# Will this change to a Trainium2 kernel pass its check?

The kernel runs 3 model parts in a row (loftr, wavlm, wan) on the 8 cores of one Trainium2 chip. It is written with Tile and Bass and kept as a source tree under src/, which a build step joins into one file. The check builds it, runs it in the instruction-level simulator with the race detector on, and compares the outputs with a reference. The source before the change passes.

## The change

~~~diff
--- a/src/common/matmul.py
+++ b/src/common/matmul.py
@@ -13,7 +13,7 @@
                 wait(t, k)
             ins = nc.tensor.matmul(
                 bank[:, t * n : (t + 1) * n],
-                lhsT=w[:, k, (first + t) * 128 : (first + t + 1) * 128],
+                lhsT=(w(k) if callable(w) else w[:, k, :])[:, (first + t) * 128 : (first + t + 1) * 128],
                 rhs=x(k) if callable(x) else x[:, k, :],
                 start=False,
                 stop=last and k == ks[-1],
--- a/src/common/norms.py
+++ b/src/common/norms.py
@@ -26,11 +26,21 @@
     h.act.then(h.nc.scalar.activation(out, x, ACT.Ln, bias=eps, scale=scale))
     return h.act.up(h.nc.scalar.activation(out, out, ACT.Exp, bias=factor, scale=-0.5))
 def gain_and_bias(h, *, x, out, gain, bias, kt, chunks=()):
-    h.dve.wait(h.dve, h.dve.n)
+    nc, act, dve = h.nc, h.act, h.dve
+    have = dve.n
+    act.wait(dve, have)
+    dve.wait(dve, have)
     for k in range(kt):
         dst = chunks[k // 3][:, k % 3, :] if chunks else out[:, k, :]
-        ins = h.nc.vector.tensor_scalar(dst, x[:, k, :], gain[:, k : k + 1], bias[:, k : k + 1], ALU.mult, ALU.add)
+        g, b = gain[:, k : k + 1], bias[:, k : k + 1]
+        if k % 3 == 2:
+            act.up(nc.scalar.activation(dst, x[:, k, :], ACT.Identity, bias=b, scale=g))
+        else:
+            ins = nc.vector.tensor_scalar(dst, x[:, k, :], g, b, ALU.mult, ALU.add)
+        if k % 3 == 1:
+            dve.up(ins)
         if chunks and k % 3 == 2:
-            h.dve.holds(chunks[k // 3], at=h.dve.up(ins))
-    return h.dve.n if chunks else h.dve.up(ins)
+            dve.holds(chunks[k // 3], at=dve.n)
+            act.holds(chunks[k // 3], at=act.n)
+    return [(dve, dve.n), (act, act.n)]
 
--- /dev/null
+++ b/src/common/warm.py
@@ -0,0 +1,6 @@
+def warm(h, k, bank, count):
+    rhs = k["ident"][:, :].unsqueeze(1).to_broadcast([128, 4, 128])
+    for _ in range(count):
+        ins = h.nc.tensor.matmul(bank[:, :], lhsT=k["ident"][:, :], rhs=rhs, start=True, stop=True)
+    return h.pe.up(ins)
+
--- a/src/loftr/attend.py
+++ b/src/loftr/attend.py
@@ -2,8 +2,9 @@
 from src.loftr.config import HEADS, KT, N, NA, PAIRS
 ALU, ACT = mybir.AluOpType, mybir.ActivationFunctionType
 BF16 = mybir.dt.bfloat16
-def inside(h, k, t):
+def inside(h, k, t, q):
     nc, pe, dve = h.nc, h.pe, h.dve
+    pe.wait(dve, q)
     mask = k["causal"][:, :].unsqueeze(1).to_broadcast([N, 6, N])
     for part in range(2):
         bank = h.bank[4 + part]
--- a/src/loftr/close.py
+++ b/src/loftr/close.py
@@ -21,7 +21,8 @@
     return norms.gain_and_bias(h, x=t["l_n"], out=t["l_h"], gain=k["vecs"][:, G_M : G_M + KT], bias=k["vecs"][:, B_M : B_M + KT], kt=KT)
 def feed_forward(h, k, t, have):
     nc, pe, act, dve = h.nc, h.pe, h.act, h.dve
-    pe.wait(dve, have)
+    for lane, count in have:
+        pe.wait(lane, count)
     hid = []
     for part in range(2):
         bank = h.bank[6 + part]
--- a/src/loftr/front.py
+++ b/src/loftr/front.py
@@ -61,33 +61,34 @@
         x = e[rows, :].rearrange("p (k n) -> p k n", **shape)
         ins = nc.vector.scalar_tensor_tensor(out, z, 1.0, x, ALU.add, ALU.max)
     return dve.up(ins)
-def project(h, s, k, t, have):
+def _weights(h, s, name):
+    def wait(tile, kk):
+        if tile == 0 and kk in (0, KT // 2):
+            h.pe.wait(*s.at["l", name, kk // (KT // 2)])
+    return wait
+def keys_values(h, s, k, t, have):
     nc, pe, act, dve = h.nc, h.pe, h.act, h.dve
     hT = t["l_h"]
-    pe.wait(dve, have)
+    for lane, count in have:
+        pe.wait(lane, count)
     pe.wait(s.small, s.small.n)
-    def weights(name):
-        def wait(tile, kk):
-            if tile == 0 and kk in (0, KT // 2):
-                pe.wait(*s.at["l", name, kk // (KT // 2)])
-        return wait
     matmul.bias_cols(nc, h.bank[3][:, 0:480], t["l_bias"][0:6, 1, :], k["pick80"], 6, N)
-    keys = pe.up(matmul.weight_cols(nc, h.bank[3], t["l_wk"], hT, range(KT), 6, N, wait=weights("k")))
-    ins = matmul.token_rows(nc, h.bank[4:6], hT, t["l_wv"], t["l_bv"], k["ones"], KT, N, 384, wait=weights("v"))
-    vals = pe.up(ins)
-    matmul.bias_cols(nc, h.bank[6][:, 0:480], t["l_bias"][0:6, 0, :], k["pick80"], 6, N)
-    qs = pe.up(matmul.weight_cols(nc, h.bank[6], t["l_wq"], hT, range(KT), 6, N, wait=weights("q")))
+    keys = pe.up(matmul.weight_cols(nc, h.bank[3], t["l_wk"], hT, range(KT), 6, N, wait=_weights(h, s, "k")))
+    vals = pe.up(matmul.token_rows(nc, h.bank[4:6], hT, t["l_wv"], t["l_bv"], k["ones"], KT, N, 384, wait=_weights(h, s, "v")))
     kT = feature_map(h, h.bank[3], keys, t["l_e1"], [(slice(0, 128), t["l_kT"][:, :, :])])
     act.wait(pe, vals)
     for part in range(2):
         src = h.bank[4 + part][0:N, 0:384].rearrange("p (a b) -> p a b", b=64)
         ins = nc.scalar.copy(t["l_v1"][:, part * 6 : part * 6 + 6, 0:64], src)
-    v1 = act.up(ins)
-    qbd = feature_map(
+    return kT, act.up(ins)
+def queries(h, k, t):
+    nc, pe = h.nc, h.pe
+    matmul.bias_cols(nc, h.bank[6][:, 0:480], t["l_bias"][0:6, 0, :], k["pick80"], 6, N)
+    qs = pe.up(matmul.weight_cols(nc, h.bank[6], t["l_wq"], t["l_h"], range(KT), 6, N))
+    return feature_map(
         h, h.bank[6], qs, t["l_e2"],
         [(slice(0, 64), t["l_qbd"][0:64, :, 0, :]), (slice(64, 128), t["l_qbd"][64:128, :, 1, :])],
     )
-    return kT, v1, qbd
 def states(h, k, t, kT, v1):
     nc, pe, act, dve = h.nc, h.pe, h.act, h.dve
     pe.wait(dve, kT)
--- a/src/loftr/layer.py
+++ b/src/loftr/layer.py
@@ -1,4 +1,5 @@
 from src.common import consts, vectors
+from src.common.warm import warm
 from src.common.lanes import GELU, LN_EXP
 from src.loftr import attend, close, front
 def _names(t, *names):
@@ -24,24 +25,28 @@
         h.pe.wait(h.pool, picks)
         h.act.wait(h.pool, zeroed)
         h.dve.wait(h.pool, zeroed)
-        kT, v1, qbd = front.project(h, s, k, t, have)
+        kT, v1 = front.keys_values(h, s, k, t, have)
         front.states(h, k, t, kT, v1)
-        h.pe.holds(*_names(t, "xrow", "kT", "knat", "v1", "h", "wk", "wv", "wq", "bias", "bv", "vrows"), *h.bank)
+        used = [*h.bank[0:6], h.bank[7]]
+        h.pe.holds(*_names(t, "xrow", "kT", "knat", "v1", "h", "wk", "wv", "bias", "bv", "vrows"), *used)
         h.pe.holds(*(k[n] for n in ("ident", "ones", "pick80")))
-        h.dve.holds(*_names(t, "xT", "c", "sq", "rs", "n", "h", "kT", "e1", "e2", "qbd", "v1", "send"), *h.bank)
+        h.dve.holds(*_names(t, "xT", "c", "sq", "rs", "n", "h", "kT", "e1", "v1", "send"), *used)
         h.dve.holds(*(k[n] for n in ("ident", "ones", "vecs")))
-        h.act.holds(*_names(t, "c", "sq", "e1", "e2", "v1", "knat", "send"), *h.bank)
-        h.pool.holds(*(k[n] for n in ("flip", "swap", "causal", "pick80", "pick64", "earlier", "every", "percore", "cols", "table", "eye")))
+        h.act.holds(*_names(t, "c", "sq", "e1", "v1", "knat", "send", "n", "h"), k["vecs"], *used)
+        h.pool.holds(t["l_qbd"], *(k[n] for n in ("flip", "swap", "causal", "pick80", "pick64", "earlier", "every", "percore", "cols", "table", "eye")))
 def inside(h, k, t):
     with h.section("loftr_inside"):
-        attend.inside(h, k, t)
-        vectors.turn(h, k["vecs"], t["l_vrows"], 12, 24, k["ident"], h.bank[6])
-        h.pe.holds(*_names(t, "kT", "qbd", "vrows"), k["ident"], *h.bank[4:7])
-        h.dve.holds(t["l_sm"], k["causal"], k["vecs"], *h.bank[4:7])
+        attend.inside(h, k, t, front.queries(h, k, t))
+        vectors.turn(h, k["vecs"], t["l_vrows"], 12, 24, k["ident"], h.bank[7])
+        warm(h, k, h.bank[3], 4)
+        h.pe.holds(*_names(t, "kT", "qbd", "vrows", "wq", "h", "bias"), k["ident"], k["pick80"], *h.bank[3:8])
+        h.act.holds(t["l_e2"])
+        h.dve.holds(*_names(t, "sm", "e2", "qbd"), k["causal"], k["vecs"], *h.bank[4:8])
 def prefix(h, k, t):
     with h.section("loftr_prefix"):
         attend.before(h, k, t)
-        h.pe.holds(t["l_got"], k["earlier"], k["every"], *h.bank[0:2])
+        warm(h, k, h.bank[7], 10)
+        h.pe.holds(t["l_got"], k["earlier"], k["every"], k["ident"], *h.bank[0:2], h.bank[7])
         h.act.holds(t["l_pre"], h.bank[0])
         h.dve.holds(t["l_pre"], h.bank[1])
 def closing(h, k, t):
@@ -54,7 +59,7 @@
         h.pe.holds(*_names(t, "sm", "v1", "qbd", "pab", "mix", "mixT", "x1b", "sq", "h", "hid", "wo", "wup", "wdown", "bias"), *h.bank)
         h.pe.holds(*(k[n] for n in ("ident", "ones", "pick80")))
         h.dve.holds(*_names(t, "rs", "mix", "x1", "xT", "c", "sq", "n", "h", "y"), k["vecs"], *h.bank)
-        h.act.holds(*_names(t, "mixT", "x1", "x1b", "c", "sq", "hid"), *h.bank)
+        h.act.holds(*_names(t, "mixT", "x1", "x1b", "c", "sq", "hid", "n", "h"), k["vecs"], *h.bank)
 def rows_out(h, k, t):
     with h.section("loftr_rows"):
         close.token_major(h, k, t)
--- a/src/schedule.py
+++ b/src/schedule.py
@@ -35,12 +35,14 @@
     wavlm.zeros(h, k, w)
     exchange.scatter(tc, (l["l_got"][:, :], l["l_send"][:, :]), pattern=exchange.ROWS)
     loftr.inside(h, k, l)
+    with h.section("small_wavlm", [s.late]):
+        wavlm_loads.small_loads(h, s.late, nc.scalar, k, w, ins)
     loftr.prefix(h, k, l)
     exchange.scatter(tc, (l["l_pab"][:, :], l["l_pre"][:, :]), pattern=exchange.ROWS)
-    with s.block(h, "stream_wavlm", gate=l["l_pab"], small=s.late):
+    with h.section("small_wan", [s.late]):
+        wan_loads.vector_rows(h, s.late, nc.scalar, k["rows2"], ins)
+    with s.block(h, "stream_wavlm", gate=l["l_pab"]):
         loftr_front.later_loads(s, l, ins, ("mdown",))
-        wavlm_loads.small_loads(h, s.late, nc.sync, k, w, ins)
-        wan_loads.vector_rows(h, s.late, nc.sync, k["rows2"], ins)
         wavlm_loads.loads(s, w, ins)
         wan_loads.slot_columns(h, s, n, ins)
     loftr.closing(h, k, l)
@@ -49,47 +51,50 @@
     wavlm.project(h, s, k, w, l["l_y"], l["l_y"][:, :, 0:NA])
     exchange.gather(tc, (flat(w["w_kg"]), flat3(w["w_ks"])), (w["w_vg"][:, :, :], w["w_vs"][:, :]))
     loftr.rows_out(h, k, l)
+    wan.keep_warm(h, k, 14)
+    wavlm.attention(h, s, k, w, l["l_y"], l["l_y"][:, :, 0:NA])
     with s.block(h, "stream_mod", gate=w["w_vg"], small=s.late):
+        wan_loads.mem_rows(s, n, ins)
         wavlm_loads.ffn_loads(s, w, ins)
         wan_loads.mod_columns(s, n, ins, 0)
         wan_loads.mod_columns(s, n, ins, 1)
         wan_loads.late_small(h, s.late, nc.sync, n, ins)
-    wavlm.attention(h, s, k, w, l["l_y"], l["l_y"][:, :, 0:NA])
     exchange.gather(tc, *((flat(w[f"w_xg{c}"]), flat3(w[f"w_nb{c}"])) for c in range(2)))
+    wan.mem_columns(h, k, n)
     wan.modulation(h, k, n)
     exchange.gather(tc, (n["n_modg"][:, :].rearrange("p (r c) -> p r c", r=8), n["n_msend"][:, :]))
     exchange.quiet_gather(tc, y0_all[:, :, :], l["l_ynat"][:, :], "R p f -> S R p f", w["w_xg1"][:, :, :, :])
     with s.block(h, "stream_cross", gate=w["w_xg1"]):
         wan_loads.cross_columns(s, n, ins)
+        wan_loads.square(s, n, ins, "cq", range(0, 1))
     wavlm.feed_forward(h, k, w)
     exchange.scatter(tc, *((flat(w[f"w_parts{c}"]), flat(w[f"w_part{c}"])) for c in range(2)))
     wan.spread(h, k, n)
-    wan.fold(h, n, range(0, 4))
-    wan.mem_columns(h, k, n)
+    wan.fold(h, n, range(0, 6))
+    wan.cross_project(h, k, n)
     with s.block(h, "stream_o", gate=w["w_parts1"]):
-        wan_loads.square(s, n, ins, "cq", range(0, 3))
+        wan_loads.square(s, n, ins, "cq", range(1, 4))
     wavlm.finish(h, k, w)
+    exchange.quiet_gather(
+        tc, n["n_kv2g"][:, :, :, :, :].rearrange("p t a r c -> p (t a) r c"), flat(n["n_kvs2"], "p t a c -> p (t a) c"),
+        "R p j c -> S p j R c", w["w_parts1"][:, :, :, :])
     wan.input_norm(h, k, n, w)
     exchange.gather(tc, (flat(n["n_ng"]), flat3(n["n_wn"])))
-    wan.fold(h, n, range(4, 6))
-    wan.cross_project(h, k, n)
-    with s.block(h, "stream_cq", gate=n["n_ng"], small=s.late):
-        wan_loads.rope_rows(h, s.late, nc.sync, n, ins)
-        wan_loads.square(s, n, ins, "cq", range(3, 4))
-        wan_loads.square(s, n, ins, "o", range(0, 2))
+    with s.block(h, "stream_cq", gate=n["n_ng"]):
+        wan_loads.square(s, n, ins, "o", range(0, 3))
+    wan.rope_tables(h, k, n)
+    wan.keep_warm(h, k, 8)
     wan.queries_keys(h, k, n)
     exchange.gather(tc, (n["n_sg"][:, :], n["n_srow"][:, :]), pattern="R p f -> S (R p) f")
-    exchange.quiet_gather(
-        tc, n["n_kv2g"][:, :, :, :, :].rearrange("p t a r c -> p (t a) r c"), flat(n["n_kvs2"], "p t a c -> p (t a) c"),
-        "R p j c -> S p j R c", n["n_sg"][:, :])
-    wan.rope_tables(h, k, n)
     wan.values_rope(h, k, n)
+    wan.keep_warm(h, k, 6, bank=5)
     with s.block(h, "stream_co", gate=n["n_sg"]):
-        wan_loads.square(s, n, ins, "o", range(2, 4))
+        wan_loads.square(s, n, ins, "o", range(3, 4))
         wan_loads.square(s, n, ins, "co", range(0, 2))
     wan.self_attention(h, k, n)
     exchange.scatter(tc, (flat(n["n_recv"]), flat(n["n_send"])))
     wan.cross_keys(h, k, n)
+    wan.keep_warm(h, k, 8)
     wan.zeros(h, n)
     wavlm.rows_out(h, k, w)
     with s.block(h, "stream_last", gate=n["n_recv"]):
@@ -99,6 +104,7 @@
         wan_loads.feed_forward(s, n, ins)
     exchange.gather(tc, *((flat(n[f"n_hg{c}"]), flat3(n[f"n_h3{c}"])) for c in range(4)))
     exchange.quiet_gather(tc, y1_all[:, :, :], w["w_ynat"][:, :], "R p f -> S R p f", n["n_hg3"][:, :, :, :])
+    wan.keep_warm(h, k, 10)
     wan.feed_forward(h, k, n)
     exchange.scatter(tc, *((flat(n[f"n_parts{c}"]), flat(n[f"n_part{c}"])) for c in range(4)))
     y0 = outs[0]
--- a/src/wan/layer.py
+++ b/src/wan/layer.py
@@ -1,5 +1,6 @@
 from src.common import ffn
 from src.common.lanes import GELU, LN_EXP
+from src.common.warm import warm
 from src.wan import close, crosskv, mod, qkv, rope, selfatt, tokens
 from src.wan.config import B_UP, KA, KB, KT, QA, QB, UP_ROWS, UP_TILES
 def _names(t, *ns):
@@ -15,6 +16,10 @@
         mod.columns(h, k, t, h.bank[7])
         h.pe.holds(*_names(t, "wmod", "sc"), h.bank[7])
         h.dve.holds(t["n_msend"], k["vecs2"], h.bank[7])
+def keep_warm(h, k, count, bank=7):
+    with h.section("warm"):
+        warm(h, k, h.bank[bank], count)
+        h.pe.holds(k["ident"], h.bank[bank])
 def mem_columns(h, k, t):
     with h.section("wan_mem"):
         crosskv.turn_mem(h, k, t, h.bank[0:3])
@@ -41,6 +46,7 @@
 def fold(h, t, rows):
     with h.section("wan_fold"):
         mod.fold(h, t, rows)
+        h.act.holds(*_names(t, "raw", "mods", "junk32"))
         h.dve.holds(*_names(t, "raw", "mods", "wf", "junk32"))
 def rope_tables(h, k, t):
     with h.section("wan_tables"):
@@ -62,12 +68,16 @@
         h.dve.holds(*_names(t, "kq", "bslot"), k["vecs2"], *h.bank[0:6])
 def values_rope(h, k, t):
     with h.section("wan_rope"):
+        done = []
+        for i, slot in enumerate((KA, KB, QA, QB)):
+            done.append(rope.rotate(
+                h, k, t, at=qkv.AT[slot], n=qkv.WIDTH[slot], bank=h.bank[i], buffer=i % 2, free=done[i - 2] if i > 1 else 0,
+                table=512 if slot == QB else 0))
         qkv.values(h, t)
-        for i, slot in enumerate((KA, KB, QA, QB)):
-            rope.rotate(h, k, t, at=qkv.AT[slot], n=qkv.WIDTH[slot], bank=h.bank[i], have=0, table=512 if slot == QB else 0)
         h.pe.holds(*_names(t, "ng", "wf", "kq"), k["swap"], *h.bank[0:4], *h.bank[6:8])
         h.act.holds(t["n_v"], *h.bank[6:8])
-        h.dve.holds(*_names(t, "v", "kq", "cs", "t1", "t2", "rot"), *h.bank[0:4], *h.bank[6:8])
+        h.pool.holds(*_names(t, "kq", "cs", "t1"))
+        h.dve.holds(*_names(t, "v", "cs", "t1", "t2", "rot"), *h.bank[0:4], *h.bank[6:8])
 def self_attention(h, k, t):
     with h.section("wan_selfatt"):
         keys, rq = selfatt.scales(h, k, t)
@@ -87,9 +97,9 @@
         x3b = tokens.cross_output(h, k, t, cmix)
         tokens.second_norm(h, k, t, x3b)
         h.table(GELU)
-        h.pe.holds(*_names(t, "mixB", "bias", "x2b", "sq", "q2p", "k2T", "p2", "pT2", "kv2g", "cmix", "wco", "x3b"))
+        h.pe.holds(*_names(t, "mixB", "bias", "x2b", "sq", "q2p", "k2T", "p2", "pT2", "kv2g", "cmix", "wco0", "wco1", "wco2", "wco3", "x3b"))
         h.pe.holds(k["pick64"], k["ones"], k["ident"], *h.bank)
-        h.act.holds(*_names(t, "x2", "x2b", "sq", "rs", "p2", "neg", "tot", "pT2", "cmix", "x3", "x3b", "c"), *h.bank)
+        h.act.holds(*_names(t, "x2", "x2b", "sq", "rs", "p2", "neg", "tot", "pT2", "cmix", "x3", "x3b", "c", "n", "mods"), *h.bank)
         h.dve.holds(*_names(t, "mixB", "x2", "mods", "q2p", "rs", "neg", "tot", "p2", "pT2", "cmix", "x3", "c", "n"), w["w_y"], *h.bank)
 def feed_forward(h, k, t):
     with h.section("wan_ffn"):
--- a/src/wan/loads.py
+++ b/src/wan/loads.py
@@ -4,6 +4,7 @@
 def slots(me):
     return (me // 2) * 3 + (me % 2) * 2, (me // 2) * 3 + 1
 def vector_rows(h, lane, engine, rows, ins):
+    lane.holds(rows)
     def up(dst, src):
         lane.up(engine.dma_start(out=dst, in_=src), 16)
     def lines(name):
@@ -20,8 +21,9 @@
     up(rows[G_CQ : G_CQ + 12, :], lines("g_cqn"))
     up(rows[G_CK : G_CK + 12, :], lines("g_ckn"))
     up(rows[B_UP : B_UP + 5, 0:112], ins["wan_b_up"].rearrange("(n p) -> n p", p=112))
+def mem_rows(s, t, ins):
+    s.halves(("n", "mem"), t["n_mem"], ins["wan_mem"], parts=1)
 def cross_columns(s, t, ins):
-    s.halves(("n", "mem"), t["n_mem"], ins["wan_mem"], parts=1)
     for i, name in enumerate(("w_ck", "w_cv")):
         s.load(t["n_wckv"][:, :, i * 192 : i * 192 + 192], weight_view(ins["wan_" + name]), t["n_wckv"])
 def mod_columns(s, t, ins, part):
@@ -35,9 +37,8 @@
         s.load(t["n_raw"][:, :, i, :], weight_view(ins["wan_" + name])[:, :, bass.ds(first * 128, 256)], t["n_raw"])
 def square(s, t, ins, name, parts):
     src = weight_view(ins["wan_w_" + name])
-    for i in parts:
-        rows = slice(3 * i, 3 * i + 3)
-        s.load(t["n_w" + name][:, rows, :], src[:, rows, :], t["n_w" + name])
+    for q in parts:
+        s.load(t[f"n_w{name}{q}"][:, :, :], src[:, 3 * q : 3 * q + 3, :], t[f"n_w{name}{q}"])
 def feed_forward(s, t, ins):
     s.load(t["n_wup"][:, :, :], weight_view(ins["wan_w_up"]), t["n_wup"])
     s.load(t["n_wdown"][:, :, :], ins["wan_w_down"].rearrange("(k p) n -> p k n", p=112), t["n_wdown"])
@@ -46,12 +47,10 @@
         lane.up(engine.dma_start(out=t["n_bias"][:, i, :], in_=ins["wan_" + name].rearrange("(n p) -> n p", p=128)), 16)
     for i, name in enumerate(("b_ck", "b_cv")):
         lane.up(engine.dma_start(out=t["n_bckv"][0:1, i * 192 : i * 192 + 192], in_=ins["wan_" + name].unsqueeze(0)), 16)
-    lane.holds(t["n_bias"], t["n_bckv"])
-def rope_rows(h, lane, engine, t, ins):
     half = h.me(engine) % 2
     for i, name in enumerate(("cos", "sin")):
         src = ins["wan_" + name].rearrange("(a p) d -> p a d", p=128)
         lane.up(engine.dma_start(out=t["n_csn"][:, i * 6 : i * 6 + 4, :], in_=src), 16)
         lane.up(engine.dma_start(out=t["n_csn"][:, i * 6 + 4 : i * 6 + 6, :], in_=src[:, bass.ds(half * 2, 2), :]), 16)
-    lane.holds(t["n_csn"])
+    lane.holds(t["n_bias"], t["n_bckv"], t["n_csn"])
 
--- a/src/wan/mod.py
+++ b/src/wan/mod.py
@@ -49,15 +49,20 @@
     dve.then(ins)
     return dve.up(nc.vector.tensor_tensor(t["n_bslot"][:, 0:6], t["n_bslot"][:, 0:6], k["vecs2"][:, B_SLOT : B_SLOT + 6], ALU.add))
 def fold(h, t, rows):
-    nc, dve = h.nc, h.dve
-    half = h.me(nc.vector) % 2
+    nc, act, dve = h.nc, h.act, h.dve
     wf = t["n_wf"][:, :, :, :].rearrange("p k (a e) c -> p k a e c", e=2)
+    halves = [h.me(e) % 2 for e in (nc.scalar, nc.vector)]
+    done = []
     for kk in rows:
         for slot in range(2):
-            at = half * 128 if slot == 0 else (1 - half) * 128
-            top, low = (t["n_raw"][:, i, :, bass.ds(at, 128)] for i in (kk, 6 + kk))
+            at = [x * 128 if slot == 0 else (1 - x) * 128 for x in halves]
+            low = t["n_raw"][:, 6 + kk, :, bass.ds(at[0], 128)]
+            top = t["n_raw"][:, kk, :, bass.ds(at[1], 128)]
             tmp = t["n_junk32"][:, slot, :, :]
-            dve.then(nc.vector.tensor_scalar(tmp, low, t["n_mods"][:, SCALE1 + 6 + kk : SCALE1 + 7 + kk], None, ALU.mult))
-            dve.then(nc.vector.scalar_tensor_tensor(
-                wf[:, kk, :, slot, :], top, t["n_mods"][:, SCALE1 + kk : SCALE1 + kk + 1], tmp, ALU.mult, ALU.add))
+            if len(done) > 1:
+                act.wait(dve, done[-2])
+            have = act.up(nc.scalar.activation(tmp, low, ACT.Copy, scale=t["n_mods"][:, SCALE1 + 6 + kk : SCALE1 + 7 + kk]))
+            dve.wait(act, have)
+            done.append(dve.up(nc.vector.scalar_tensor_tensor(
+                wf[:, kk, :, slot, :], top, t["n_mods"][:, SCALE1 + kk : SCALE1 + kk + 1], tmp, ALU.mult, ALU.add)))
 
--- a/src/wan/plan.py
+++ b/src/wan/plan.py
@@ -1,9 +1,9 @@
 from src.common.arena import BF16, F32
 ROWS = [
     ("n_wmod", [128, 12, 1152], BF16, "W1", 36864),
-    ("n_wo", [128, 12, 1536], BF16, "W1", 0),
-    ("n_wcq", [128, 12, 1536], BF16, "W1", 36864),
-    ("n_wco", [128, 12, 1536], BF16, "W2", 0),
+    *((f"n_wo{q}", [128, 3, 1536], BF16, "W1", 9216 * q) for q in range(4)),
+    *((f"n_wcq{q}", [128, 3, 1536], BF16, "W1", 36864 + 9216 * q) for q in range(4)),
+    *((f"n_wco{q}", [128, 3, 1536], BF16, "W2", 9216 * q) for q in range(4)),
     ("n_wup", [128, 12, 560], BF16, "W1", 0),
     ("n_wdown", [112, 5, 1536], BF16, "W1", 13440),
     *((f"n_hg{c}", [128, 8, 3, 64], BF16, "W1", 36864 + 3072 * c) for c in range(4)),
@@ -32,14 +32,14 @@
     ("n_bckv", [1, 384], BF16, "CK", 8544),
     ("n_wn", [128, 6, 64], BF16, "AC", 29888),
     ("n_ng", [128, 8, 6, 64], BF16, "W2", 18432),
-    ("n_csn", [128, 12, 64], BF16, "AC", 35264),
+    ("n_csn", [128, 12, 64], BF16, "W1", 64512),
     ("n_dup", [128, 12, 128], BF16, "W2", 24576),
     ("n_cs", [128, 2, 768], BF16, "WM", 24576),
     ("n_kq", [128, 1792], BF16, "WM", 0),
     ("n_rot", [128, 1792], BF16, "WM", 3584),
     ("n_sqr", [128, 2, 512], BF16, "WM", 7168),
-    ("n_t1", [128, 512], BF16, "WM", 9216),
-    ("n_t2", [128, 512], BF16, "WM", 10240),
+    ("n_t1", [128, 2, 512], BF16, "WM", 9216),
+    ("n_t2", [128, 2, 512], BF16, "AC", 33472),
     ("n_rk", [128, 512], F32, "WM", 11264),
     ("n_p", [128, 3, 512], BF16, "WM", 13312),
     ("n_v", [128, 4, 256], BF16, "WM", 16384),
--- a/src/wan/rope.py
+++ b/src/wan/rope.py
@@ -14,15 +14,17 @@
         lane, copy = (act, nc.scalar.copy) if b else (dve, nc.vector.tensor_copy)
         lane.wait(pe, turned)
         lane.up(copy(t["n_cs"][:, b, :], view))
-def rotate(h, k, t, *, at, n, bank, have, table=0):
-    nc, pe, dve = h.nc, h.pe, h.dve
+def rotate(h, k, t, *, at, n, bank, buffer, free, table=0):
+    nc, pe, dve, pool = h.nc, h.pe, h.dve, h.pool
     x = t["n_kq"][:, at : at + n]
-    pe.wait(dve, have)
     done = pe.up(nc.tensor.matmul(bank[:, 0:n], lhsT=k["swap"][:, :], rhs=x, start=True, stop=True))
     cos, sin = (t["n_cs"][:, i, table : table + n] for i in (0, 1))
-    dve.wait(dve, dve.n)
-    nc.vector.tensor_tensor(t["n_t1"][:, 0:n], x, cos, ALU.mult)
+    t1, t2 = (t[name][:, buffer, 0:n] for name in ("n_t1", "n_t2"))
+    pool.wait(dve, free)
+    first = pool.up(nc.gpsimd.tensor_tensor(t1, x, cos, ALU.mult))
     dve.wait(pe, done)
-    dve.then(nc.vector.tensor_tensor(t["n_t2"][:, 0:n], bank[:, 0:n], sin, ALU.mult))
-    return dve.up(nc.vector.tensor_tensor(t["n_rot"][:, at : at + n], t["n_t1"][:, 0:n], t["n_t2"][:, 0:n], ALU.add))
+    dve.wait(dve, free)
+    dve.then(nc.vector.tensor_tensor(t2, bank[:, 0:n], sin, ALU.mult))
+    dve.wait(pool, first)
+    return dve.up(nc.vector.tensor_tensor(t["n_rot"][:, at : at + n], t1, t2, ALU.add))
 
--- a/src/wan/tokens.py
+++ b/src/wan/tokens.py
@@ -5,6 +5,8 @@
 ALU, ACT = mybir.AluOpType, mybir.ActivationFunctionType
 def tiles(bank, n=N):
     return bank[:, 0 : 6 * n].rearrange("p (k n) -> p k n", n=n)
+def quarters(t, name):
+    return lambda k: t[f"n_w{name}{k // 3}"][:, k % 3, :]
 def gated(h, t, *, banks, done, gate, base, out):
     nc, dve = h.nc, h.dve
     counts = []
@@ -26,9 +28,9 @@
         j, i = divmod(head, 3)
         return t["n_mixB"][:, j, :] if i == 1 else recv[:, 2 * j + i // 2, 0, :]
     done = matmul.square(
-        h, banks=h.bank[2:4], w=t["n_wo"], x=mix, bias=t["n_bias"][:, 0, :], pick=k["pick64"],
+        h, banks=h.bank[2:4], w=quarters(t, "o"), x=mix, bias=t["n_bias"][:, 0, :], pick=k["pick64"],
         ready=[lambda: pe.wait(dve, mixB), lambda: None])
-    pe.holds(t["n_wo"], t["n_recv"], at=done[1])
+    pe.holds(*(t[f"n_wo{q}"] for q in range(4)), t["n_recv"], at=done[1])
     x2 = gated(h, t, banks=h.bank[2:4], done=done, gate=GATE1, base=lambda b: y, out="n_x2")
     counts = []
     for b in range(2):
@@ -39,9 +41,9 @@
     nc, pe, act, dve = h.nc, h.pe, h.act, h.dve
     banks = h.bank[5:7]
     done = matmul.square(
-        h, banks=banks, w=t["n_wcq"], x=t["n_x2b"], bias=t["n_bias"][:, 1, :], pick=k["pick64"],
+        h, banks=banks, w=quarters(t, "cq"), x=t["n_x2b"], bias=t["n_bias"][:, 1, :], pick=k["pick64"],
         ready=halves(lambda c: pe.wait(act, c), x2b))
-    pe.holds(t["n_wcq"], at=done[1])
+    pe.holds(*(t[f"n_wcq{q}"] for q in range(4)), at=done[1])
     total = h.bank[7][:, 0:N]
     for b, bank in enumerate(banks):
         act.wait(pe, done[b])
@@ -91,7 +93,7 @@
 def cross_output(h, k, t, cmix):
     nc, pe, act, dve = h.nc, h.pe, h.act, h.dve
     done = matmul.square(
-        h, banks=h.bank[2:4], w=t["n_wco"], x=t["n_cmix"], bias=t["n_bias"][:, 2, :], pick=k["pick64"],
+        h, banks=h.bank[2:4], w=quarters(t, "co"), x=t["n_cmix"], bias=t["n_bias"][:, 2, :], pick=k["pick64"],
         ready=halves(lambda c: pe.wait(*c), cmix))
     x3b = []
     for b in range(2):
--- a/src/wavlm/attend.py
+++ b/src/wavlm/attend.py
@@ -5,10 +5,10 @@
 def window_attention(h, s, k, t):
     nc, pe, act, dve = h.nc, h.pe, h.act, h.dve
     first = (h.me(nc.tensor) // 4) * 4
-    window = h.me(nc.scalar) // 4
+    window = h.me(nc.sync) // 4
     vg = t["w_vg"][:, :, :].rearrange("p (w a b) f -> p w a b f", w=2, a=2)
     for b in range(2):
-        s.v.up(nc.scalar.dma_start(out=t["w_vn"][b * 64 : b * 64 + 64, :, :], in_=vg[:, window, :, b, :]), 16)
+        s.v.up(nc.sync.dma_start(out=t["w_vn"][b * 64 : b * 64 + 64, :, :], in_=vg[:, window, :, b, :]), 16)
     s.v.holds(t["w_vn"], t["w_vg"])
     def score(pair, out):
         nc.tensor.matmul(out, lhsT=k["flip"][:, :], rhs=t["w_pos"][:, pair, :], start=True, stop=False, skip_group_check=True)
--- a/src/wavlm/close.py
+++ b/src/wavlm/close.py
@@ -22,7 +22,8 @@
     act.wait(dve, x1)
     x1b = act.up(nc.scalar.copy(t["w_x1b"][:, :, :], t["w_x1"][:, :, :]))
     have = _norm(h, k, t, "w_x1", "w_x1b", x1b, G_A, B_A, "w_n")
-    act.wait(dve, have)
+    act.wait(*have[0])
+    act.wait(*have[1])
     for c in range(2):
         act.holds(t[f"w_nb{c}"], at=act.up(nc.scalar.copy(t[f"w_nb{c}"][:, :, :], t["w_n"][:, 3 * c : 3 * c + 3, :])))
 def finish(h, k, t):
--- a/src/wavlm/layer.py
+++ b/src/wavlm/layer.py
@@ -29,7 +29,7 @@
         h.table(GELU)
         h.pe.holds(*_names(t, "kg", "qbd", "pos", "p", "vn", "pT", "mixT", "wo", "bias", "x1b", "sq"), *used)
         h.pe.holds(*(k[n] for n in ("ident", "flip", "pick64", "ones")))
-        h.act.holds(*_names(t, "p", "pT", "neg", "sum", "mixT", "x1", "x1b", "c", "sq", "rs", "n"), *used)
+        h.act.holds(*_names(t, "p", "pT", "neg", "sum", "mixT", "x1", "x1b", "c", "sq", "rs", "n"), k["vecs2"], *used)
         h.dve.holds(*_names(t, "p", "pT", "neg", "sum", "vn", "mixT", "x1", "c", "rs", "n"), src, k["vecs2"], *used)
 def feed_forward(h, k, t):
     with h.section("wavlm_ffn"):
@@ -47,7 +47,7 @@
         close.finish(h, k, t)
         h.pe.holds(*_names(t, "parts0", "parts1", "bias", "x2b", "sq"), k["pick64"], k["ident"], k["ones"], *used)
         h.dve.holds(*_names(t, "x2", "n", "c", "rs", "y"), k["vecs2"], *used)
-        h.act.holds(*_names(t, "x2", "x2b", "c", "sq", "rs"), *used)
+        h.act.holds(*_names(t, "x2", "x2b", "c", "sq", "rs", "y"), k["vecs2"], *used)
 def rows_out(h, k, t):
     with h.section("wavlm_rows"):
         close.token_major(h, k, t)
~~~

## Review

The diff reorders src/schedule.py: fold, rope_tables, mem_columns and several streams move, and keep_warm bursts on banks 7 and 5 are added. The question for these lines: what is the original order of sections from the first exchange up to queries_keys, against which each moved tile and bank must be compared?

~~~text
$ cat -n src/schedule.py | sed -n '1,80p'
1	from src.common import consts, exchange
2	from src.common.arena import Arena, BF16
3	from src.common.lanes import Hands, Lane
4	from src.common.stream import Stream
5	from src.loftr import front as loftr_front
6	from src.loftr import layer as loftr
7	from src.loftr import plan as loftr_plan
8	from src.loftr.config import NA, NB
9	from src.wan import layer as wan
10	from src.wan import loads as wan_loads
11	from src.wan import plan as wan_plan
12	from src.wavlm import layer as wavlm
13	from src.wavlm import plan as wavlm_plan
14	from src.wavlm import qkv as wavlm_loads
15	def flat(t, pattern="p a b c -> p a (b c)"):
16	    return t[:, :, :, :].rearrange(pattern)
17	def flat3(t):
18	    return t[:, :, :].rearrange("p a b -> p (a b)")
19	def run(tc, ins, outs):
20	    nc = tc.nc
21	    arena = Arena(nc)
22	    h = Hands(tc)
23	    s = Stream(tc)
24	    s.small, s.rows, s.late, s.v = (Lane(tc, None, n) for n in ("small", "rows", "late", "v"))
25	    k = arena.plan(consts.ROWS)
26	    l, w, n = arena.plan(loftr_plan.ROWS), arena.plan(wavlm_plan.ROWS), arena.plan(wan_plan.ROWS)
27	    ins = {name: v[:] for name, v in ins.items()}
28	    ins["table"] = nc.inline_tensor(consts.table_data(), name="table_in")[:, :]
29	    ins["percore"] = nc.inline_tensor(consts.per_core_data().reshape(8 * 128, consts.PER_CORE), name="percore_in")[:, :]
30	    y0_all = nc.dram_tensor("y0_all", [8, 80, 768], BF16)
31	    y1_all = nc.dram_tensor("y1_all", [8, 64, 768], BF16)
32	    loftr.opening(h, s, k, l, ins)
33	    with s.block(h, "stream_loftr"):
34	        loftr_front.later_loads(s, l, ins, ("o", "mup"))
35	    wavlm.zeros(h, k, w)
36	    exchange.scatter(tc, (l["l_got"][:, :], l["l_send"][:, :]), pattern=exchange.ROWS)
37	    loftr.inside(h, k, l)
38	    loftr.prefix(h, k, l)
39	    exchange.scatter(tc, (l["l_pab"][:, :], l["l_pre"][:, :]), pattern=exchange.ROWS)
40	    with s.block(h, "stream_wavlm", gate=l["l_pab"], small=s.late):
41	        loftr_front.later_loads(s, l, ins, ("mdown",))
42	        wavlm_loads.small_loads(h, s.late, nc.sync, k, w, ins)
43	        wan_loads.vector_rows(h, s.late, nc.sync, k["rows2"], ins)
44	        wavlm_loads.loads(s, w, ins)
45	        wan_loads.slot_columns(h, s, n, ins)
46	    loftr.closing(h, k, l)
47	    wavlm.vector_table(h, k, w)
48	    wan.cond(h, k, n)
49	    wavlm.project(h, s, k, w, l["l_y"], l["l_y"][:, :, 0:NA])
50	    exchange.gather(tc, (flat(w["w_kg"]), flat3(w["w_ks"])), (w["w_vg"][:, :, :], w["w_vs"][:, :]))
51	    loftr.rows_out(h, k, l)
52	    with s.block(h, "stream_mod", gate=w["w_vg"], small=s.late):
53	        wavlm_loads.ffn_loads(s, w, ins)
54	        wan_loads.mod_columns(s, n, ins, 0)
55	        wan_loads.mod_columns(s, n, ins, 1)
56	        wan_loads.late_small(h, s.late, nc.sync, n, ins)
57	    wavlm.attention(h, s, k, w, l["l_y"], l["l_y"][:, :, 0:NA])
58	    exchange.gather(tc, *((flat(w[f"w_xg{c}"]), flat3(w[f"w_nb{c}"])) for c in range(2)))
59	    wan.modulation(h, k, n)
60	    exchange.gather(tc, (n["n_modg"][:, :].rearrange("p (r c) -> p r c", r=8), n["n_msend"][:, :]))
61	    exchange.quiet_gather(tc, y0_all[:, :, :], l["l_ynat"][:, :], "R p f -> S R p f", w["w_xg1"][:, :, :, :])
62	    with s.block(h, "stream_cross", gate=w["w_xg1"]):
63	        wan_loads.cross_columns(s, n, ins)
64	    wavlm.feed_forward(h, k, w)
65	    exchange.scatter(tc, *((flat(w[f"w_parts{c}"]), flat(w[f"w_part{c}"])) for c in range(2)))
66	    wan.spread(h, k, n)
67	    wan.fold(h, n, range(0, 4))
68	    wan.mem_columns(h, k, n)
69	    with s.block(h, "stream_o", gate=w["w_parts1"]):
70	        wan_loads.square(s, n, ins, "cq", range(0, 3))
71	    wavlm.finish(h, k, w)
72	    wan.input_norm(h, k, n, w)
73	    exchange.gather(tc, (flat(n["n_ng"]), flat3(n["n_wn"])))
74	    wan.fold(h, n, range(4, 6))
75	    wan.cross_project(h, k, n)
76	    with s.block(h, "stream_cq", gate=n["n_ng"], small=s.late):
77	        wan_loads.rope_rows(h, s.late, nc.sync, n, ins)
78	        wan_loads.square(s, n, ins, "cq", range(3, 4))
79	        wan_loads.square(s, n, ins, "o", range(0, 2))
80	    wan.queries_keys(h, k, n)
~~~

Lines 66 to 80 of src/schedule.py gave the old order up to queries_keys: rope_rows loaded in stream_cq, after the n_ng gather; the rest of the order lies beyond line 80. The diff changes rope.rotate in src/wan/rope.py, and n_t1, n_t2 and n_csn in src/wan/plan.py. The question here: where does each placed tile of that plan lie, and which tiles share its bytes?

~~~text
$ cat -n src/wan/plan.py | sed -n '1,76p'
1	from src.common.arena import BF16, F32
2	ROWS = [
3	    ("n_wmod", [128, 12, 1152], BF16, "W1", 36864),
4	    ("n_wo", [128, 12, 1536], BF16, "W1", 0),
5	    ("n_wcq", [128, 12, 1536], BF16, "W1", 36864),
6	    ("n_wco", [128, 12, 1536], BF16, "W2", 0),
7	    ("n_wup", [128, 12, 560], BF16, "W1", 0),
8	    ("n_wdown", [112, 5, 1536], BF16, "W1", 13440),
9	    *((f"n_hg{c}", [128, 8, 3, 64], BF16, "W1", 36864 + 3072 * c) for c in range(4)),
10	    *((f"n_part{c}", [128, 8, 3, 64], BF16, "W1", 49152 + 3072 * c) for c in range(4)),
11	    *((f"n_parts{c}", [128, 8, 3, 64], BF16, "W1", 61440 + 3072 * c) for c in range(4)),
12	    ("n_raw", [128, 12, 3, 256], BF16, "WM", 0),
13	    ("n_wckv", [128, 12, 384], BF16, "WM", 18432),
14	    ("n_wf", [128, 6, 6, 128], BF16, "WF", 0),
15	    ("n_mem", [128, 2, 1536], BF16, "W1", 18432),
16	    ("n_memT", [128, 12, 256], BF16, "W1", 24576),
17	    ("n_junk", [128, 1536], BF16, "W2", 27648),
18	    ("n_junk32", [128, 2, 3, 128], F32, "W2", 30720),
19	    ("n_kvs2", [128, 2, 2, 192], BF16, "AC", 23744),
20	    ("n_kv2g", [128, 2, 2, 8, 192], BF16, "AC", 0),
21	    ("n_k2T", [128, 12, 256], BF16, "AC", 12288),
22	    ("n_modg", [128, 72], F32, "CK", 15456),
23	    ("n_mods", [128, 72], F32, "CK", 15744),
24	    ("n_sc", [128, 12], BF16, "CK", 16032),
25	    ("n_mod0", [128, 12], BF16, "CK", 16064),
26	    ("n_bslot", [128, 8], F32, "CK", 16096),
27	    ("n_btmp", [128, 6], F32, "CK", 16320),
28	    ("n_msend", [128, 9], F32, "CK", 16160),
29	    ("n_gg", [128, 12], F32, "CK", 16224),
30	    ("n_r2", [128, 2], F32, "CK", 16288),
31	    ("n_bias", [12, 4, 128], BF16, "CK", 7264),
32	    ("n_bckv", [1, 384], BF16, "CK", 8544),
33	    ("n_wn", [128, 6, 64], BF16, "AC", 29888),
34	    ("n_ng", [128, 8, 6, 64], BF16, "W2", 18432),
35	    ("n_csn", [128, 12, 64], BF16, "AC", 35264),
36	    ("n_dup", [128, 12, 128], BF16, "W2", 24576),
37	    ("n_cs", [128, 2, 768], BF16, "WM", 24576),
38	    ("n_kq", [128, 1792], BF16, "WM", 0),
39	    ("n_rot", [128, 1792], BF16, "WM", 3584),
40	    ("n_sqr", [128, 2, 512], BF16, "WM", 7168),
41	    ("n_t1", [128, 512], BF16, "WM", 9216),
42	    ("n_t2", [128, 512], BF16, "WM", 10240),
43	    ("n_rk", [128, 512], F32, "WM", 11264),
44	    ("n_p", [128, 3, 512], BF16, "WM", 13312),
45	    ("n_v", [128, 4, 256], BF16, "WM", 16384),
46	    ("n_pT", [128, 4, 768], BF16, "WM", 18432),
47	    ("n_srow", [1, 1024], BF16, "AC", 25280),
48	    ("n_sg", [8, 1024], BF16, "AC", 31424),
49	    ("n_neg", [128, 6], F32, "AC", 23296),
50	    ("n_tot", [128, 6], F32, "AC", 23328),
51	    ("n_rq", [128, 6], F32, "AC", 23360),
52	    ("n_send", [128, 8, 2, 64], BF16, "AC", 18432),
53	    ("n_recv", [128, 8, 2, 64], BF16, "AC", 20480),
54	    ("n_mixB", [128, 4, 64], BF16, "AC", 22784),
55	    ("n_x2", [128, 12, 64], F32, "W2", 36864),
56	    ("n_x2b", [128, 12, 64], BF16, "W2", 39936),
57	    ("n_x3", [128, 12, 64], F32, "W2", 41472),
58	    ("n_x3b", [128, 12, 64], BF16, "W2", 44544),
59	    ("n_q2p", [128, 6, 4, 64], BF16, "WM", 0),
60	    ("n_p2", [128, 6, 256], BF16, "WM", 3072),
61	    ("n_pT2", [128, 12, 128], BF16, "WM", 6144),
62	    ("n_cmix", [128, 12, 64], BF16, "WM", 9216),
63	    ("n_c", [128, 12, 64], F32, "WM", 10752),
64	    ("n_sq", [128, 12, 64], BF16, "WM", 13824),
65	    ("n_n", [128, 12, 64], BF16, "WM", 15360),
66	    *((f"n_h3{c}", [128, 3, 64], BF16, "WM", 16896 + 384 * c) for c in range(4)),
67	    ("n_rs", [128, 64], F32, "AC", 22528),
68	    ("n_hid", [112, 5, 512], BF16, "WM", 18432),
69	    ("n_y", [128, 12, 64], BF16, "WM", 0),
70	    ("n_ynat", [128, 768], BF16, "WM", 3072),
71	    ("n_yall", [128, 8, 768], BF16, "AC", 0),
72	]
~~~

src/wan/plan.py and its diff answered: n_csn holds 12*64*2 = 1536 bytes, now at W1 64512, and n_wcq3 starts at 36864+3*9216 = 64512. Hazard A: stream_o loads n_wcq3 before rope_tables runs. Hazard B: n_t2 at AC 33472. Hazard C: two-buffer rotation. The question: what does rope.py, changed by the diff, read and write?

~~~text
$ cat -n src/wan/rope.py | sed -n '1,28p'
1	from concourse import mybir
2	ALU = mybir.AluOpType
3	BF16 = mybir.dt.bfloat16
4	def tables(h, k, t, banks):
5	    nc, pe, act, dve = h.nc, h.pe, h.act, h.dve
6	    out = t["n_dup"][:, :, :].rearrange("p a (i u) -> p a i u", u=2)
7	    dup = dve.up(nc.vector.tensor_copy(out, t["n_csn"][:, :, :].unsqueeze(3).to_broadcast([128, 12, 64, 2])))
8	    pe.wait(dve, dup)
9	    for b, bank in enumerate(banks):
10	        view = bank[:, 0:384].bitcast(BF16)
11	        for i in range(6):
12	            ins = nc.tensor.transpose(view[:, i * 128 : i * 128 + 128], t["n_dup"][:, b * 6 + i, :], k["ident"][:, :])
13	        turned = pe.up(ins)
14	        lane, copy = (act, nc.scalar.copy) if b else (dve, nc.vector.tensor_copy)
15	        lane.wait(pe, turned)
16	        lane.up(copy(t["n_cs"][:, b, :], view))
17	def rotate(h, k, t, *, at, n, bank, have, table=0):
18	    nc, pe, dve = h.nc, h.pe, h.dve
19	    x = t["n_kq"][:, at : at + n]
20	    pe.wait(dve, have)
21	    done = pe.up(nc.tensor.matmul(bank[:, 0:n], lhsT=k["swap"][:, :], rhs=x, start=True, stop=True))
22	    cos, sin = (t["n_cs"][:, i, table : table + n] for i in (0, 1))
23	    dve.wait(dve, dve.n)
24	    nc.vector.tensor_tensor(t["n_t1"][:, 0:n], x, cos, ALU.mult)
25	    dve.wait(pe, done)
26	    dve.then(nc.vector.tensor_tensor(t["n_t2"][:, 0:n], bank[:, 0:n], sin, ALU.mult))
27	    return dve.up(nc.vector.tensor_tensor(t["n_rot"][:, at : at + n], t["n_t1"][:, 0:n], t["n_t2"][:, 0:n], ALU.add))
~~~

The section code in src/wan/layer.py, changed by the diff, is opened. The question: which lanes hold n_csn, n_dup, n_cs, n_raw and n_junk32 in fold, rope_tables, queries_keys and values_rope?

~~~text
$ cat -n src/wan/layer.py | sed -n '1,80p'
1	from src.common import ffn
2	from src.common.lanes import GELU, LN_EXP
3	from src.wan import close, crosskv, mod, qkv, rope, selfatt, tokens
4	from src.wan.config import B_UP, KA, KB, KT, QA, QB, UP_ROWS, UP_TILES
5	def _names(t, *ns):
6	    return [t["n_" + n] for n in ns]
7	def cond(h, k, t):
8	    with h.section("wan_cond"):
9	        mod.silu(h, k, t)
10	        h.table(LN_EXP)
11	        h.act.holds(t["n_mods"], k["vecs2"])
12	        h.dve.holds(*_names(t, "sc", "mods"), k["vecs2"])
13	def modulation(h, k, t):
14	    with h.section("wan_mod"):
15	        mod.columns(h, k, t, h.bank[7])
16	        h.pe.holds(*_names(t, "wmod", "sc"), h.bank[7])
17	        h.dve.holds(t["n_msend"], k["vecs2"], h.bank[7])
18	def mem_columns(h, k, t):
19	    with h.section("wan_mem"):
20	        crosskv.turn_mem(h, k, t, h.bank[0:3])
21	        h.pe.holds(*_names(t, "mem", "memT"), k["ident"], *h.bank[0:3])
22	        h.act.holds(t["n_memT"], h.bank[1])
23	        h.dve.holds(t["n_memT"], h.bank[0], h.bank[2])
24	def cross_project(h, k, t):
25	    with h.section("wan_cross_project"):
26	        crosskv.project(h, k, t, h.bank[3:5])
27	        h.pe.holds(*_names(t, "memT", "wckv", "bckv"), k["ones"], *h.bank[3:5])
28	        h.act.holds(t["n_kvs2"], h.bank[4])
29	        h.dve.holds(t["n_kvs2"], h.bank[3])
30	def cross_keys(h, k, t):
31	    with h.section("wan_keys"):
32	        crosskv.keys(h, k, t, h.bank[0:3])
33	        h.pe.holds(t["n_kv2g"], k["ident"], *h.bank[0:3])
34	        h.act.holds(*_names(t, "kv2g", "junk", "r2", "gg", "k2T"), *h.bank[0:3])
35	        h.dve.holds(*_names(t, "kv2g", "gg", "r2", "k2T"), k["vecs2"], *h.bank[0:3])
36	def spread(h, k, t):
37	    with h.section("wan_spread"):
38	        mod.slot_bias(h, k, t, h.bank[5], mod.spread(h, t))
39	        h.pe.holds(*_names(t, "raw", "mod0"), h.bank[5])
40	        h.dve.holds(*_names(t, "mod0", "modg", "mods", "bslot", "btmp"), k["vecs2"], k["percore"], h.bank[5])
41	def fold(h, t, rows):
42	    with h.section("wan_fold"):
43	        mod.fold(h, t, rows)
44	        h.dve.holds(*_names(t, "raw", "mods", "wf", "junk32"))
45	def rope_tables(h, k, t):
46	    with h.section("wan_tables"):
47	        rope.tables(h, k, t, h.bank[4:6])
48	        h.pe.holds(t["n_dup"], k["ident"], *h.bank[4:6])
49	        h.act.holds(t["n_cs"], h.bank[5])
50	        h.dve.holds(*_names(t, "csn", "dup", "cs"), h.bank[4])
51	def input_norm(h, k, t, w):
52	    with h.section("wan_input"):
53	        close.input_norm(h, k, t, w, lambda i: None)
54	        h.pe.holds(w["w_y"], w["w_sq"], k["ones"], *h.bank[6:8])
55	        h.act.holds(w["w_c"], w["w_sq"], w["w_rs"], h.bank[7])
56	        h.dve.holds(w["w_y"], w["w_c"], w["w_rs"], t["n_wn"], *h.bank[6:8])
57	def queries_keys(h, k, t):
58	    with h.section("wan_qk"):
59	        qkv.project(h, k, t)
60	        h.pe.holds(*_names(t, "ng", "wf", "sqr"), k["cols"], *h.bank[0:6])
61	        h.act.holds(*_names(t, "sqr", "bslot"), *h.bank[0:6])
62	        h.dve.holds(*_names(t, "kq", "bslot"), k["vecs2"], *h.bank[0:6])
63	def values_rope(h, k, t):
64	    with h.section("wan_rope"):
65	        qkv.values(h, t)
66	        for i, slot in enumerate((KA, KB, QA, QB)):
67	            rope.rotate(h, k, t, at=qkv.AT[slot], n=qkv.WIDTH[slot], bank=h.bank[i], have=0, table=512 if slot == QB else 0)
68	        h.pe.holds(*_names(t, "ng", "wf", "kq"), k["swap"], *h.bank[0:4], *h.bank[6:8])
69	        h.act.holds(t["n_v"], *h.bank[6:8])
70	        h.dve.holds(*_names(t, "v", "kq", "cs", "t1", "t2", "rot"), *h.bank[0:4], *h.bank[6:8])
71	def self_attention(h, k, t):
72	    with h.section("wan_selfatt"):
73	        keys, rq = selfatt.scales(h, k, t)
74	        selfatt.attention(h, k, t, keys, rq)
75	        h.pe.holds(*_names(t, "sg", "rot", "p", "v", "pT"), k["ones"], k["ident"], *h.bank)
76	        h.act.holds(*_names(t, "rk", "rq", "p", "neg", "tot", "pT", "send", "bslot"), *h.bank)
77	        h.dve.holds(*_names(t, "rk", "rq", "rot", "p", "neg", "tot", "pT", "send", "bslot"), k["percore"], *h.bank)
78	def zeros(h, t):
79	    with h.section("wan_zeros"):
80	        h.pool.up(h.nc.gpsimd.memset(t["n_q2p"][:, :, 1:3, :], 0.0))
~~~

rope.py line 7 showed that nc.vector copies n_csn into n_dup, and layer.py line 50 holds it for dve; the changed order puts that after stream_o loads n_wcq3 at W1 64512. The question for this listing: which functions and classes in src/common place tiles, hold them and open blocks, as Arena and Stream are imported in src/schedule.py?

~~~text
$ grep -rnE '^class |def |tile\(|tile_pool|add_dep|release' src/common
src/common/arena.py:4:def region_starts():
src/common/arena.py:11:class Arena:
src/common/arena.py:12:    def __init__(self, nc):
src/common/arena.py:17:    def place(self, name, shape, dtype, region, offset=0):
src/common/arena.py:25:    def plan(self, rows):
src/common/stream.py:4:class Stream:
src/common/stream.py:5:    def __init__(self, tc):
src/common/stream.py:11:    def block(self, h, name, gate=None, small=None):
src/common/stream.py:18:    def load(self, dst, src, holds, engine=None):
src/common/stream.py:27:    def halves(self, key, dst, w, parts=2):
src/common/stream.py:33:def weight_view(w):
src/common/lanes.py:3:class Lane:
src/common/lanes.py:4:    def __init__(self, tc, engine, name):
src/common/lanes.py:6:    def up(self, ins, by=1):
src/common/lanes.py:10:    def then(self, ins):
src/common/lanes.py:13:    def wait(self, lane, count):
src/common/lanes.py:16:    def holds(self, *tensors, at=None):
src/common/lanes.py:18:class Hands:
src/common/lanes.py:19:    def __init__(self, tc):
src/common/lanes.py:29:    def me(self, engine):
src/common/lanes.py:34:    def table(self, name):
src/common/lanes.py:37:    def section(self, name, extra=()):
src/common/consts.py:26:def table_data():
src/common/consts.py:36:    same = np.tile(np.eye(16, dtype=np.float32), (8, 8))
src/common/consts.py:44:def per_core_data():
src/common/consts.py:49:def first(h, k):
src/common/consts.py:52:def selectors(h, k):
src/common/consts.py:54:    def pick(name, n):
src/common/consts.py:59:def rest(h, k):
src/common/vectors.py:3:def load_rows(lane, engine, rows, vectors):
src/common/vectors.py:7:def turn(h, cols, rows, first, count, identity, bank):
src/common/ffn.py:4:def up(h, *, x, w, bias, hid, tiles, rows, banks):
src/common/ffn.py:20:def down(h, *, hid, w, part, tiles, rows, banks, have, reuse):
src/common/ffn.py:42:def fold(h, k, *, parts, bias, banks):
src/common/matmul.py:3:def bias_cols(nc, out, bias, pick, tiles, n, first=0):
src/common/matmul.py:8:def weight_cols(nc, bank, w, x, ks, tiles, n, first=0, wait=None, last=True):
src/common/matmul.py:23:def transposes(nc, outs, ins, identity):
src/common/matmul.py:28:def token_rows(nc, banks, x, w, bias, ones, kt, n, width, wait=None):
src/common/matmul.py:38:def square(h, *, banks, w, x, bias, pick, ready, n=64):
src/common/exchange.py:3:def _sends(tc, pairs, **how):
(53 lines in all)
~~~

The listing pointed to src/common/arena.py, stream.py and lanes.py as the code deciding placement and holding. The question for lanes.py: what do holds record, and does a lane count restart at a section's start?

~~~text
$ cat -n src/common/lanes.py | sed -n '1,60p'
1	from contextlib import contextmanager
2	LN_EXP, GELU = "natural_log_exp_and_others", "gelu_apprx_tanh_and_others"
3	class Lane:
4	    def __init__(self, tc, engine, name):
5	        self.e, self.sem, self.n, self.held = engine, tc.alloc_semaphore(name), 0, []
6	    def up(self, ins, by=1):
7	        ins.then_inc(self.sem, by)
8	        self.n += by
9	        return self.n
10	    def then(self, ins):
11	        self.wait(self, self.up(ins))
12	        return self.n
13	    def wait(self, lane, count):
14	        if count:
15	            self.e.wait_ge(lane.sem, count)
16	    def holds(self, *tensors, at=None):
17	        self.held.append((at, [t[:] for t in tensors]))
18	class Hands:
19	    def __init__(self, tc):
20	        self.tc, self.nc = tc, tc.nc
21	        nc = tc.nc
22	        self.pe, self.act, self.dve, self.pool = (
23	            Lane(tc, e, n) for e, n in ((nc.tensor, "pe"), (nc.scalar, "act"), (nc.vector, "dve"), (nc.gpsimd, "pool"))
24	        )
25	        self.sp = Lane(tc, nc.sync, "sp")
26	        self.lanes = [self.pe, self.act, self.dve, self.pool, self.sp]
27	        self._me = {}
28	        self.bank = [nc.alloc_psum_tensor(f"bank{i}", [128, 512]) for i in range(8)]
29	    def me(self, engine):
30	        key = str(engine.engine)
31	        if key not in self._me:
32	            self._me[key] = engine.partition_id()
33	        return self._me[key]
34	    def table(self, name):
35	        self.nc.scalar.preload_act_table_set(name)
36	    @contextmanager
37	    def section(self, name, extra=()):
38	        done = {}
39	        lanes = [*self.lanes, *extra]
40	        for lane in lanes:
41	            lane.n, lane.held = 0, []
42	        with self.tc.tile_critical(name=name, done=done):
43	            yield
44	            for lane in lanes:
45	                assert lane.n or not lane.held, f"{name}: {lane.sem} holds tensors but never counts"
46	                if lane.n:
47	                    done[(lane.sem, lane.n)] = []
48	                for at, tensors in lane.held:
49	                    done.setdefault((lane.sem, at or lane.n), []).extend(tensors)
~~~

The listing also pointed to src/common/stream.py lines 4 to 33, and the changed order in src/schedule.py puts the load of n_wcq3 into stream_o. The question: what does Stream.load wait for before it overwrites bytes in region W1, and what does the gate of a block do?

~~~text
$ cat -n src/common/stream.py | sed -n '1,36p'
1	from contextlib import contextmanager
2	from src.common.lanes import Lane
3	RING = 12
4	class Stream:
5	    def __init__(self, tc):
6	        self.tc = tc
7	        self.ring = [Lane(tc, tc.nc.sync, f"ring{i}") for i in range(RING)]
8	        self.turn = 0
9	        self.at = {}
10	    @contextmanager
11	    def block(self, h, name, gate=None, small=None):
12	        with h.section(name, [*self.ring, *([small] if small else [])]):
13	            if gate is not None:
14	                sp = self.tc.nc.sync
15	                h.sp.up(sp.keepalive_nop([sp.lower_ap(gate[:])]))
16	                h.sp.holds(gate)
17	            yield
18	    def load(self, dst, src, holds, engine=None):
19	        lane = self.ring[self.turn % RING]
20	        self.turn += 1
21	        engine = engine or self.tc.nc.sync
22	        if lane.n:
23	            engine.wait_ge(lane.sem, lane.n)
24	        lane.up(engine.dma_start(out=dst, in_=src), 16)
25	        lane.holds(holds, at=lane.n)
26	        return lane, lane.n
27	    def halves(self, key, dst, w, parts=2):
28	        src = weight_view(w)
29	        kt = src.shape[1]
30	        for i in range(parts):
31	            rows = slice(i * kt // parts, (i + 1) * kt // parts)
32	            self.at[(*key, i)] = self.load(dst[:, rows, :], src[:, rows, :], dst)
33	def weight_view(w):
34	    return w.rearrange("(k p) n -> p k n", p=128)
~~~

The listing pointed to src/common/arena.py lines 4 to 25 for placement, on which the shared bytes of n_csn and n_wcq3 rest. The question: does Arena place each tile at a fixed region offset with overlap allowed, and where do the regions start?

~~~text
$ cat -n src/common/arena.py | sed -n '1,34p'
1	from concourse import mybir
2	BF16, F32 = mybir.dt.bfloat16, mybir.dt.float32
3	SIZES = dict(W1=73728, W2=46080, WM=27648, WF=9216, CK=16384, AC=38912)
4	def region_starts():
5	    at, out = 0, {}
6	    for name, size in SIZES.items():
7	        out[name] = at
8	        at += size
9	    return out, at
10	STARTS, TOTAL = region_starts()
11	class Arena:
12	    def __init__(self, nc):
13	        self.nc = nc
14	        self.base = -(-nc.sbuf_base // 32) * 32
15	        self.fence = nc.alloc_sbuf_tensor("arena", [128, TOTAL], mybir.dt.uint8, align_bytes=32)
16	        self.placed = {}
17	    def place(self, name, shape, dtype, region, offset=0):
18	        size = mybir.dt.size(dtype)
19	        for n in shape[1:]:
20	            size *= n
21	        assert offset % 32 == 0 and offset + size <= SIZES[region], (name, offset, size, region)
22	        t = self.nc.alloc_sbuf_tensor_at(name, list(shape), dtype, offset=self.base + STARTS[region] + offset)
23	        self.placed[name] = t
24	        return t
25	    def plan(self, rows):
26	        return {name: self.place(name, shape, dtype, region, offset) for name, shape, dtype, region, offset in rows}
~~~

lanes.py line 42 wraps each section in tile_critical with the done map; arena.py line 22 places at fixed offsets without liveness, and stream.py lines 22 to 23 wait for the ring lane. Whether Tile orders by bytes was not shown. The question: where do lib/concourse files decide overlaps, stale reads and races?

~~~text
$ grep -rnE 'def tile_critical|[Uu]ninitiali[sz]ed|[Ss]tale|another tensor|overlapping (tensor|region|bytes)|class .*Race|def .*overlap|unwritten' lib/concourse
(library or docs, not printed)
~~~

The grep pointed to tile_rust.pyi line 849 (tile_critical) and race_detector.pyi lines 41 to 52; neither line shows whether order follows bytes or handles. Hazard A stays: the same bytes at W1 64512. The question: what do docs state on tile_critical, tensors allocated at chosen offsets, and reading bytes that another tensor wrote?

~~~text
$ grep -rnE 'tile_critical|alloc_sbuf_tensor_at|other tensor|another tensor|overlap.*(address|bytes)|last wr(ote|itten)|uninitiali[sz]ed' docs
(library or docs, not printed)
~~~

The stub at tile_rust.pyi line 849, named by the grep of lib/concourse for tile_critical, is opened. The question: what does its text say of ordering a section after earlier readers and writers, by address or by tensor handle?

~~~text
$ cat -n lib/concourse/tile_rust.pyi | sed -n '845,904p'
(library or docs, not printed)
~~~

The docs grep pointed to 02-tile.md line 154: tensors that alloc_sbuf_tensor_at placed on shared bytes under different names count as aliases, and for sections with done= Tile orders, outside a section's body and at its edges, their accesses as it does overlapping accesses to a single tensor. So rope_tables likely follows the n_wcq3 load instead of racing it; for tile_critical the stub showed a signature alone. The question: does the simulator reject a read of SBUF bytes that another tensor wrote, or return them?

~~~text
$ grep -rnE 'simulator.*(SBUF|stale|overwrit|unwritten|owner|different tensor|NaN)|(SBUF|tensor).*(raises|poison|NaN).*(read|wrote)|last wrote' docs/trainium-docs/memories
(library or docs, not printed)
~~~

The memory pages did not show whether the simulator rejects an SBUF read of another tensor's bytes. Hazard A fires on the lines read; B and C remain open apart from what the diff shows. The question for this run: does the check stop on the n_csn read in rope.py line 7?

## Verdict

1. The change moves n_csn from AC 35264 to W1 64512, loads it in late_small during stream_mod, and leaves rope_tables after stream_cq. It splits n_wcq into quarters and moves the load of quarter 3 from stream_cq into stream_o, where quarters 1 and 2 were loaded before too; quarter 0 goes from stream_o to stream_cross.
2. n_csn takes 12*64*2 = 1536 bytes, W1 64512 to 66048. n_wcq3 starts at 36864+3*9216 = 64512. All bytes of n_csn are shared. n_wmod ends at 36864+12*1152*2 = 64512, so it spares them.
3. Before, src/wan/plan.py line 35 put n_csn in AC, and src/schedule.py line 77 loaded it in stream_cq.
4. Now the order is stream_mod (n_csn), stream_o (n_wcq3), then rope_tables, where src/wan/rope.py line 7 copies n_csn into n_dup. Arena.place (arena.py line 22) checks no lifetimes.
5. By 02-tile.md (critical sections with done=), accesses to tensors that alloc_sbuf_tensor_at placed on shared bytes under different names are ordered, outside a section's body and at its edges, as overlapping accesses to a single tensor would be. In the order of the source both writes precede the read: a deadlock or a data race is unlikely, but dve reads weights of n_wcq3 as cosines and sines.
6. Open: n_t2 at AC 33472, the added act holds, the warm bursts, and the pool and dve waits in rotate. None was followed to a failure. Whether the simulator rejects the read or returns wrong values was not shown; a rejected read is weighed as likelier.

Forecast: bad read.

## The check

~~~text
tile_stack_loftr_wavlm_wan.py: 37 modules, 1865 lines
E   concourse.bass_interp.WorkerFailure: Worker process crashed during simulation: 1 (exit code 1), 2 (exit code 1), 3 (exit code 1), 4 (exit code 1), 5 (exit code 1), 6 (exit code 1), 7 (exit code 1), 8 (exit code 1)
E   Worker 1 raised RuntimeError: Attempt to read data for sbuf tensor timed_kernel/n_csn_233 (id: 146) accessed memory that's potentially conflicting with
E     - timed_kernel/n_wcq3_191 (debug: Some(OpDebugInfo(OpDebugInfoData { op_name: None, tensorizer_id: None, filename: Some("tile_stack_loftr_wavlm_wan.py"), lineno: Some(25), bass_funcname: Some("common_arena__Arena.place"), kernel_name: Some("test_tile_stack_loftr_wavlm_wan:timed_kernel"), 
E    [len(self.mem_ids) = 185]
E   caused by RuntimeError: in instruction I-1850: OpDebugInfo(OpDebugInfoData { op_name: None, tensorizer_id: None, filename: Some("tile_stack_loftr_wavlm_wan.py"), lineno: Some(1132), bass_funcname: Some("wan_rope__tables"), kernel_name: Some("test_tile_stack_loftr_wavlm_wan:timed_kernel"), 
E   (The other workers' errors are in this exception's `raised`, and on stderr.)
1 failed
~~~

## Finding the cause

The run answered: the read of n_csn in rope.tables met bytes written through n_wcq3, so hazard A fired. A cure by a later load of n_wcq3 has to fit the other owners of W1 64512. The question: which tiles of which plans lie in regions W1 and W2?

~~~text
$ grep -rnE '"W1"|"W2"' src
src/wan/plan.py:3:    ("n_wmod", [128, 12, 1152], BF16, "W1", 36864),
src/wan/plan.py:4:    *((f"n_wo{q}", [128, 3, 1536], BF16, "W1", 9216 * q) for q in range(4)),
src/wan/plan.py:5:    *((f"n_wcq{q}", [128, 3, 1536], BF16, "W1", 36864 + 9216 * q) for q in range(4)),
src/wan/plan.py:6:    *((f"n_wco{q}", [128, 3, 1536], BF16, "W2", 9216 * q) for q in range(4)),
src/wan/plan.py:7:    ("n_wup", [128, 12, 560], BF16, "W1", 0),
src/wan/plan.py:8:    ("n_wdown", [112, 5, 1536], BF16, "W1", 13440),
src/wan/plan.py:9:    *((f"n_hg{c}", [128, 8, 3, 64], BF16, "W1", 36864 + 3072 * c) for c in range(4)),
src/wan/plan.py:10:    *((f"n_part{c}", [128, 8, 3, 64], BF16, "W1", 49152 + 3072 * c) for c in range(4)),
src/wan/plan.py:11:    *((f"n_parts{c}", [128, 8, 3, 64], BF16, "W1", 61440 + 3072 * c) for c in range(4)),
src/wan/plan.py:15:    ("n_mem", [128, 2, 1536], BF16, "W1", 18432),
src/wan/plan.py:16:    ("n_memT", [128, 12, 256], BF16, "W1", 24576),
src/wan/plan.py:17:    ("n_junk", [128, 1536], BF16, "W2", 27648),
src/wan/plan.py:18:    ("n_junk32", [128, 2, 3, 128], F32, "W2", 30720),
src/wan/plan.py:34:    ("n_ng", [128, 8, 6, 64], BF16, "W2", 18432),
src/wan/plan.py:35:    ("n_csn", [128, 12, 64], BF16, "W1", 64512),
src/wan/plan.py:36:    ("n_dup", [128, 12, 128], BF16, "W2", 24576),
src/wan/plan.py:55:    ("n_x2", [128, 12, 64], F32, "W2", 36864),
src/wan/plan.py:56:    ("n_x2b", [128, 12, 64], BF16, "W2", 39936),
src/wan/plan.py:57:    ("n_x3", [128, 12, 64], F32, "W2", 41472),
src/wan/plan.py:58:    ("n_x3b", [128, 12, 64], BF16, "W2", 44544),
src/wavlm/plan.py:3:    ("w_wk", [128, 6, 768], BF16, "W2", 0),
src/wavlm/plan.py:4:    ("w_wv", [128, 6, 768], BF16, "W2", 9216),
src/wavlm/plan.py:5:    ("w_wq", [128, 6, 768], BF16, "W2", 18432),
src/wavlm/plan.py:6:    ("w_wo", [128, 6, 768], BF16, "W2", 27648),
src/wavlm/plan.py:7:    ("w_wup", [128, 6, 384], BF16, "W2", 36864),
src/wavlm/plan.py:8:    ("w_wdown", [128, 3, 768], BF16, "W2", 41472),
src/wavlm/plan.py:31:    *((f"w_xg{c}", [128, 8, 3, 64], BF16, "W2", 3072 * c) for c in range(2)),
src/wavlm/plan.py:32:    *((f"w_part{c}", [128, 8, 3, 64], BF16, "W2", 6144 + 3072 * c) for c in range(2)),
src/wavlm/plan.py:33:    *((f"w_parts{c}", [128, 8, 3, 64], BF16, "W2", 12288 + 3072 * c) for c in range(2)),
src/loftr/plan.py:3:    ("l_wk", [128, 6, 768], BF16, "W1", 0),
src/loftr/plan.py:4:    ("l_wv", [128, 6, 768], BF16, "W1", 9216),
src/loftr/plan.py:5:    ("l_wq", [128, 6, 768], BF16, "W1", 18432),
src/loftr/plan.py:6:    ("l_wo", [128, 6, 768], BF16, "W1", 27648),
src/loftr/plan.py:7:    ("l_wup", [128, 6, 1536], BF16, "W1", 36864),
src/loftr/plan.py:8:    ("l_wdown", [128, 12, 768], BF16, "W1", 55296),
~~~

The changed src/schedule.py is read at the lines of the failing order, named by the first review. The question: where does cross_project stand against stream_o, rope_tables against stream_cq, and where could the load of n_wcq3 go after rope_tables and before its reader?

~~~text
$ cat -n src/schedule.py | sed -n '50,115p'
50	    wan.cond(h, k, n)
51	    wavlm.project(h, s, k, w, l["l_y"], l["l_y"][:, :, 0:NA])
52	    exchange.gather(tc, (flat(w["w_kg"]), flat3(w["w_ks"])), (w["w_vg"][:, :, :], w["w_vs"][:, :]))
53	    loftr.rows_out(h, k, l)
54	    wan.keep_warm(h, k, 14)
55	    wavlm.attention(h, s, k, w, l["l_y"], l["l_y"][:, :, 0:NA])
56	    with s.block(h, "stream_mod", gate=w["w_vg"], small=s.late):
57	        wan_loads.mem_rows(s, n, ins)
58	        wavlm_loads.ffn_loads(s, w, ins)
59	        wan_loads.mod_columns(s, n, ins, 0)
60	        wan_loads.mod_columns(s, n, ins, 1)
61	        wan_loads.late_small(h, s.late, nc.sync, n, ins)
62	    exchange.gather(tc, *((flat(w[f"w_xg{c}"]), flat3(w[f"w_nb{c}"])) for c in range(2)))
63	    wan.mem_columns(h, k, n)
64	    wan.modulation(h, k, n)
65	    exchange.gather(tc, (n["n_modg"][:, :].rearrange("p (r c) -> p r c", r=8), n["n_msend"][:, :]))
66	    exchange.quiet_gather(tc, y0_all[:, :, :], l["l_ynat"][:, :], "R p f -> S R p f", w["w_xg1"][:, :, :, :])
67	    with s.block(h, "stream_cross", gate=w["w_xg1"]):
68	        wan_loads.cross_columns(s, n, ins)
69	        wan_loads.square(s, n, ins, "cq", range(0, 1))
70	    wavlm.feed_forward(h, k, w)
71	    exchange.scatter(tc, *((flat(w[f"w_parts{c}"]), flat(w[f"w_part{c}"])) for c in range(2)))
72	    wan.spread(h, k, n)
73	    wan.fold(h, n, range(0, 6))
74	    wan.cross_project(h, k, n)
75	    with s.block(h, "stream_o", gate=w["w_parts1"]):
76	        wan_loads.square(s, n, ins, "cq", range(1, 4))
77	    wavlm.finish(h, k, w)
78	    exchange.quiet_gather(
79	        tc, n["n_kv2g"][:, :, :, :, :].rearrange("p t a r c -> p (t a) r c"), flat(n["n_kvs2"], "p t a c -> p (t a) c"),
80	        "R p j c -> S p j R c", w["w_parts1"][:, :, :, :])
81	    wan.input_norm(h, k, n, w)
82	    exchange.gather(tc, (flat(n["n_ng"]), flat3(n["n_wn"])))
83	    with s.block(h, "stream_cq", gate=n["n_ng"]):
84	        wan_loads.square(s, n, ins, "o", range(0, 3))
85	    wan.rope_tables(h, k, n)
86	    wan.keep_warm(h, k, 8)
87	    wan.queries_keys(h, k, n)
88	    exchange.gather(tc, (n["n_sg"][:, :], n["n_srow"][:, :]), pattern="R p f -> S (R p) f")
89	    wan.values_rope(h, k, n)
90	    wan.keep_warm(h, k, 6, bank=5)
91	    with s.block(h, "stream_co", gate=n["n_sg"]):
92	        wan_loads.square(s, n, ins, "o", range(3, 4))
93	        wan_loads.square(s, n, ins, "co", range(0, 2))
94	    wan.self_attention(h, k, n)
95	    exchange.scatter(tc, (flat(n["n_recv"]), flat(n["n_send"])))
96	    wan.cross_keys(h, k, n)
97	    wan.keep_warm(h, k, 8)
98	    wan.zeros(h, n)
99	    wavlm.rows_out(h, k, w)
100	    with s.block(h, "stream_last", gate=n["n_recv"]):
101	        wan_loads.square(s, n, ins, "co", range(2, 4))
102	    wan.token_stages(h, k, n, w)
103	    with s.block(h, "stream_ffn"):
104	        wan_loads.feed_forward(s, n, ins)
105	    exchange.gather(tc, *((flat(n[f"n_hg{c}"]), flat3(n[f"n_h3{c}"])) for c in range(4)))
106	    exchange.quiet_gather(tc, y1_all[:, :, :], w["w_ynat"][:, :], "R p f -> S R p f", n["n_hg3"][:, :, :, :])
107	    wan.keep_warm(h, k, 10)
108	    wan.feed_forward(h, k, n)
109	    exchange.scatter(tc, *((flat(n[f"n_parts{c}"]), flat(n[f"n_part{c}"])) for c in range(4)))
110	    y0 = outs[0]
111	    nc.scalar.dma_start(out=y0[0:512, :].rearrange("(r p) f -> r p f", p=NA), in_=y0_all[:, 0:NA, :])
112	    nc.scalar.dma_start(out=y0[512:640, :].rearrange("(r p) f -> r p f", p=NB), in_=y0_all[:, NA:, :])
113	    nc.scalar.dma_start(out=outs[1][:, :].rearrange("(r p) f -> r p f", p=NA), in_=y1_all[:, :, :])
114	    wan.finish(h, k, n)
115	    exchange.gather(tc, (n["n_yall"][:, :, :], n["n_ynat"][:, :]))
~~~

The users of the quarters are listed, because src/wan/tokens.py holds n_wcq0 to n_wcq3 in the diff. The question: which functions read n_wcq, load it through square, or touch n_csn, n_dup and n_cs?

~~~text
$ grep -rnE 'wcq|csn|n_dup|"n_cs"|"cs"|quarters|cross_queries|square\(' src
src/wan/tokens.py:8:def quarters(t, name):
src/wan/tokens.py:30:    done = matmul.square(
src/wan/tokens.py:31:        h, banks=h.bank[2:4], w=quarters(t, "o"), x=mix, bias=t["n_bias"][:, 0, :], pick=k["pick64"],
src/wan/tokens.py:43:    done = matmul.square(
src/wan/tokens.py:44:        h, banks=banks, w=quarters(t, "cq"), x=t["n_x2b"], bias=t["n_bias"][:, 1, :], pick=k["pick64"],
src/wan/tokens.py:46:    pe.holds(*(t[f"n_wcq{q}"] for q in range(4)), at=done[1])
src/wan/tokens.py:95:    done = matmul.square(
src/wan/tokens.py:96:        h, banks=h.bank[2:4], w=quarters(t, "co"), x=t["n_cmix"], bias=t["n_bias"][:, 2, :], pick=k["pick64"],
src/wan/layer.py:54:        h.pe.holds(t["n_dup"], k["ident"], *h.bank[4:6])
src/wan/layer.py:55:        h.act.holds(t["n_cs"], h.bank[5])
src/wan/layer.py:56:        h.dve.holds(*_names(t, "csn", "dup", "cs"), h.bank[4])
src/wan/layer.py:79:        h.pool.holds(*_names(t, "kq", "cs", "t1"))
src/wan/layer.py:80:        h.dve.holds(*_names(t, "v", "cs", "t1", "t2", "rot"), *h.bank[0:4], *h.bank[6:8])
src/wan/rope.py:6:    out = t["n_dup"][:, :, :].rearrange("p a (i u) -> p a i u", u=2)
src/wan/rope.py:7:    dup = dve.up(nc.vector.tensor_copy(out, t["n_csn"][:, :, :].unsqueeze(3).to_broadcast([128, 12, 64, 2])))
src/wan/rope.py:12:            ins = nc.tensor.transpose(view[:, i * 128 : i * 128 + 128], t["n_dup"][:, b * 6 + i, :], k["ident"][:, :])
src/wan/rope.py:16:        lane.up(copy(t["n_cs"][:, b, :], view))
src/wan/rope.py:21:    cos, sin = (t["n_cs"][:, i, table : table + n] for i in (0, 1))
src/wan/plan.py:5:    *((f"n_wcq{q}", [128, 3, 1536], BF16, "W1", 36864 + 9216 * q) for q in range(4)),
src/wan/plan.py:35:    ("n_csn", [128, 12, 64], BF16, "W1", 64512),
src/wan/plan.py:36:    ("n_dup", [128, 12, 128], BF16, "W2", 24576),
src/wan/plan.py:37:    ("n_cs", [128, 2, 768], BF16, "WM", 24576),
src/wan/loads.py:38:def square(s, t, ins, name, parts):
src/wan/loads.py:53:        lane.up(engine.dma_start(out=t["n_csn"][:, i * 6 : i * 6 + 4, :], in_=src), 16)
src/wan/loads.py:54:        lane.up(engine.dma_start(out=t["n_csn"][:, i * 6 + 4 : i * 6 + 6, :], in_=src[:, bass.ds(half * 2, 2), :]), 16)
src/wan/loads.py:55:    lane.holds(t["n_bias"], t["n_bckv"], t["n_csn"])
src/schedule.py:69:        wan_loads.square(s, n, ins, "cq", range(0, 1))
src/schedule.py:76:        wan_loads.square(s, n, ins, "cq", range(1, 4))
src/schedule.py:84:        wan_loads.square(s, n, ins, "o", range(0, 3))
src/schedule.py:92:        wan_loads.square(s, n, ins, "o", range(3, 4))
src/schedule.py:93:        wan_loads.square(s, n, ins, "co", range(0, 2))
src/schedule.py:101:        wan_loads.square(s, n, ins, "co", range(2, 4))
src/common/matmul.py:38:def square(h, *, banks, w, x, bias, pick, ready, n=64):
~~~

The W1 listing answered: besides n_wcq3 and n_csn, l_wdown and later n_parts1 cover W1 64512; in src/schedule.py rope_tables stands at line 85, before stream_co at line 91. Hazard B stays open: n_t2 at AC 33472 takes 2*512*2 = 2048 bytes. The question: which tiles lie in AC there?

~~~text
$ grep -rnE '"AC"' src
src/wan/plan.py:19:    ("n_kvs2", [128, 2, 2, 192], BF16, "AC", 23744),
src/wan/plan.py:20:    ("n_kv2g", [128, 2, 2, 8, 192], BF16, "AC", 0),
src/wan/plan.py:21:    ("n_k2T", [128, 12, 256], BF16, "AC", 12288),
src/wan/plan.py:33:    ("n_wn", [128, 6, 64], BF16, "AC", 29888),
src/wan/plan.py:42:    ("n_t2", [128, 2, 512], BF16, "AC", 33472),
src/wan/plan.py:47:    ("n_srow", [1, 1024], BF16, "AC", 25280),
src/wan/plan.py:48:    ("n_sg", [8, 1024], BF16, "AC", 31424),
src/wan/plan.py:49:    ("n_neg", [128, 6], F32, "AC", 23296),
src/wan/plan.py:50:    ("n_tot", [128, 6], F32, "AC", 23328),
src/wan/plan.py:51:    ("n_rq", [128, 6], F32, "AC", 23360),
src/wan/plan.py:52:    ("n_send", [128, 8, 2, 64], BF16, "AC", 18432),
src/wan/plan.py:53:    ("n_recv", [128, 8, 2, 64], BF16, "AC", 20480),
src/wan/plan.py:54:    ("n_mixB", [128, 4, 64], BF16, "AC", 22784),
src/wan/plan.py:67:    ("n_rs", [128, 64], F32, "AC", 22528),
src/wan/plan.py:71:    ("n_yall", [128, 8, 768], BF16, "AC", 0),
src/wavlm/plan.py:16:    ("w_vg", [64, 8, 768], BF16, "AC", 0),
src/wavlm/plan.py:17:    ("w_kg", [128, 8, 6, 64], BF16, "AC", 12288),
src/wavlm/plan.py:18:    ("w_ks", [128, 6, 64], BF16, "AC", 18432),
src/wavlm/plan.py:19:    ("w_neg", [128, 6], F32, "AC", 19200),
src/wavlm/plan.py:20:    ("w_sum", [128, 6], F32, "AC", 19232),
src/wavlm/plan.py:21:    ("w_x1", [128, 6, 64], F32, "AC", 19456),
src/wavlm/plan.py:22:    ("w_x1b", [128, 6, 64], BF16, "AC", 20992),
src/wavlm/plan.py:23:    ("w_rs", [128, 64], F32, "AC", 21760),
src/wavlm/plan.py:24:    ("w_sq", [128, 6, 64], BF16, "AC", 22016),
src/wavlm/plan.py:25:    ("w_p", [128, 6, 256], BF16, "AC", 25280),
src/wavlm/plan.py:26:    ("w_pT", [128, 12, 128], BF16, "AC", 28352),
src/wavlm/plan.py:27:    ("w_c", [128, 6, 64], F32, "AC", 31424),
src/wavlm/plan.py:28:    ("w_n", [128, 6, 64], F32, "AC", 32960),
src/wavlm/plan.py:29:    *((f"w_nb{c}", [128, 3, 64], BF16, "AC", 34496 + 384 * c) for c in range(2)),
src/wavlm/plan.py:30:    ("w_hid", [128, 3, 512], BF16, "AC", 35264),
src/wavlm/plan.py:34:    ("w_x2", [128, 6, 64], F32, "AC", 25280),
src/wavlm/plan.py:35:    ("w_x2b", [128, 6, 64], BF16, "AC", 26816),
src/wavlm/plan.py:36:    ("w_y", [128, 6, 64], BF16, "AC", 27584),
src/wavlm/plan.py:37:    ("w_ynat", [64, 768], BF16, "AC", 28352),
src/common/consts.py:23:    ("eye", [128, 128], F32, "AC", 0),
src/common/consts.py:24:    ("table", [128, TABLE - 128], F32, "AC", 20864),
src/loftr/plan.py:12:    ("l_xrow", [80, 768], BF16, "AC", 1856),
src/loftr/plan.py:13:    ("l_xT", [128, 6, 80], BF16, "AC", 3392),
src/loftr/plan.py:14:    ("l_c", [128, 6, 80], F32, "AC", 4352),
src/loftr/plan.py:15:    ("l_sq", [128, 6, 80], BF16, "AC", 6272),
(61 lines in all)
~~~

The diff moves qkv.values behind the four rotations in values_rope. The question for src/wan/qkv.py: do values wait on any count of dve, act or pe that the earlier rotations in the same section could reach?

~~~text
$ cat -n src/wan/qkv.py | sed -n '1,70p'
1	from concourse import bass, mybir
2	from src.wan.config import G_SLOT, KA, KB, QA, QB, VA
3	ALU, ACT = mybir.AluOpType, mybir.ActivationFunctionType
4	AT = {KA: 0, KB: 512, QA: 1024, QB: 1536}
5	WIDTH = {KA: 512, KB: 512, QA: 512, QB: 256}
6	def project(h, k, t):
7	    nc, pe, act, dve = h.nc, h.pe, h.act, h.dve
8	    ng, wf = t["n_ng"], t["n_wf"]
9	    half = h.me(nc.tensor) % 2
10	    cols = k["cols"]
11	    squares, have, sums = {}, {}, []
12	    rows = {KA: h.bank[4], KB: h.bank[4], QA: h.bank[5], QB: h.bank[5]}
13	    def add_squares(slot):
14	        sq = t["n_sqr"][:, order.index(slot) % 2, 0 : WIDTH[slot]]
15	        pe.wait(act, squares[slot])
16	        out = rows[slot]
17	        if slot == QB:
18	            for i in range(2):
19	                ins = nc.tensor.matmul(
20	                    out[0:1, i * 256 : i * 256 + 256], lhsT=cols[:, 2 + i : 3 + i], rhs=sq, start=False, stop=True, skip_group_check=True)
21	        else:
22	            which = 1 if slot == KB else 0
23	            ins = nc.tensor.matmul(
24	                out[0:1, :], lhsT=cols[:, which : which + 1], rhs=sq, start=slot != KB, stop=slot == KB, skip_group_check=True)
25	        sums.append(pe.up(ins))
26	    order = [KA, KB, QA, QB]
27	    for i, slot in enumerate(order):
28	        n = WIDTH[slot]
29	        out = h.bank[i][:, 0:n]
30	        for kk in range(6):
31	            rhs = ng[:, bass.ds(half * 4, 4), kk, :] if slot == QB else ng[:, :, kk, :]
32	            ins = nc.tensor.matmul(out, lhsT=wf[:, kk, slot, :], rhs=rhs, start=kk == 0, stop=kk == 5)
33	        done = pe.up(ins)
34	        if i:
35	            add_squares(order[i - 1])
36	        act.wait(pe, done)
37	        if i >= 2:
38	            act.wait(pe, sums[i - 2])
39	        squares[slot] = act.up(nc.scalar.activation(t["n_sqr"][:, i % 2, 0:n], out, ACT.Square, bias=t["n_bslot"][:, slot : slot + 1]))
40	        dve.wait(act, squares[slot])
41	        have[slot] = dve.up(nc.vector.tensor_scalar(
42	            t["n_kq"][:, AT[slot] : AT[slot] + n], out, t["n_bslot"][:, slot : slot + 1],
43	            k["vecs2"][:, G_SLOT + slot : G_SLOT + slot + 1], ALU.add, ALU.mult))
44	    add_squares(QB)
45	    act.wait(pe, sums[1])
46	    act.up(nc.scalar.copy(t["n_srow"][0:1, 0:512], h.bank[4][0:1, :]))
47	    act.holds(t["n_srow"], at=act.n)
48	    dve.wait(pe, sums[3])
49	    dve.up(nc.vector.tensor_copy(t["n_srow"][0:1, 512:1024], h.bank[5][0:1, :]))
50	    dve.holds(t["n_srow"], at=dve.n)
51	    return have
52	def values(h, t):
53	    nc, pe, act, dve = h.nc, h.pe, h.act, h.dve
54	    for b in range(2):
55	        bank = h.bank[6 + b]
56	        for r in range(4 * b, 4 * b + 4):
57	            out = bank[(r % 2) * 64 : (r % 2) * 64 + 64, ((r // 2) % 2) * 256 : ((r // 2) % 2) * 256 + 256]
58	            for kk in range(6):
59	                ins = nc.tensor.matmul(
60	                    out, lhsT=t["n_ng"][:, r, kk, :], rhs=t["n_wf"][:, kk, VA : VA + 2, :], start=kk == 0, stop=kk == 5,
61	                    skip_group_check=True,
62	                )
63	        done = pe.up(ins)
64	        lane, copy = (act, nc.scalar.copy) if b else (dve, nc.vector.tensor_copy)
65	        lane.wait(pe, done)
66	        lane.up(copy(t["n_v"][:, 2 * b : 2 * b + 2, :], bank[:, :].rearrange("p (a c) -> p a c", a=2)))
~~~

The AC listing answered: w_n ends at 32960+6*64*4 = 34496, w_nb1 at 34496+2*384 = 35264, under n_t2, and earlier wavlm stages name them. qkv.values waits on the count from its own pe.up. The question for this run: does the check pass with n_wcq3 loaded after rope_tables?

The message names a read through n_csn in wan_rope__tables (src/wan/rope.py line 7) that found bytes written through n_wcq3. src/wan/plan.py line 35 puts n_csn at W1 64512, and line 5 starts n_wcq3 at 36864+3*9216 = 64512. late_small fills n_csn in stream_mod (src/schedule.py line 61); stream_o then loads n_wcq1 to n_wcq3 (line 76); rope_tables reads n_csn at line 85. The message shows that the weights landed on the table before this read. The change set it off with range(1, 4) in stream_o together with the new place of n_csn. The cure loads n_wcq3 in stream_co, after rope_tables and before token_stages (line 102).

~~~diff
--- a/src/schedule.py
+++ b/src/schedule.py
@@ -73,7 +73,7 @@
     wan.fold(h, n, range(0, 6))
     wan.cross_project(h, k, n)
     with s.block(h, "stream_o", gate=w["w_parts1"]):
-        wan_loads.square(s, n, ins, "cq", range(1, 4))
+        wan_loads.square(s, n, ins, "cq", range(1, 3))
     wavlm.finish(h, k, w)
     exchange.quiet_gather(
         tc, n["n_kv2g"][:, :, :, :, :].rearrange("p t a r c -> p (t a) r c"), flat(n["n_kvs2"], "p t a c -> p (t a) c"),
@@ -90,6 +90,7 @@
     wan.keep_warm(h, k, 6, bank=5)
     with s.block(h, "stream_co", gate=n["n_sg"]):
         wan_loads.square(s, n, ins, "o", range(3, 4))
+        wan_loads.square(s, n, ins, "cq", range(3, 4))
         wan_loads.square(s, n, ins, "co", range(0, 2))
     wan.self_attention(h, k, n)
     exchange.scatter(tc, (flat(n["n_recv"]), flat(n["n_send"])))
~~~

The read of n_csn will likely find its own bytes, since n_wcq3 is now written after rope_tables. The kernel will likely pass the check; a further fault elsewhere in the change, hidden until now by this stop, remains possible.

~~~text
tile_stack_loftr_wavlm_wan.py: 37 modules, 1866 lines
Relative error of output 0 in the simulator: 3.018e-03
Relative error of output 1 in the simulator: 8.437e-03
Relative error of output 2 in the simulator: 8.072e-03
1 passed
~~~

The fix was run again with one part left out at a time (lines of the changed kernel):
- src/schedule.py:76: needed; without it: E   concourse.bass_interp.WorkerFailure: Worker process crashed during simulation: 1 (exit code 1), 2 (exit code 1), 3 (exit code 1), 4 (exit code 1), 5 (exit code 1), 6 (exit code 1), 7 (exit code 1)
- src/schedule.py:93: needed; without it: E   concourse.bass_interp.WorkerFailure: Worker process crashed during simulation: 1 (exit code 1), 2 (exit code 1), 3 (exit code 1), 4 (exit code 1), 5 (exit code 1), 6 (exit code 1), 7 (exit code 1)

## Why

The change moved n_csn in src/wan/plan.py from AC 35264 to W1 64512, where n_wcq3 also begins (36864+3*9216). In the changed src/schedule.py, stream_mod loads n_csn, stream_o then loads n_wcq3, and rope_tables afterwards reads n_csn in src/wan/rope.py line 7. The first run bears this out: the read through n_csn in wan_rope__tables was reported as potentially conflicting with n_wcq3. With the n_wcq3 load moved from stream_o to stream_co, after rope_tables, the check passed. The reruns with one half of that patch left out crashed, but their printed lines name no tile.

In these runs, loading n_wcq3 over n_csn before rope_tables read it failed, while separate bytes for the two in the original source, and the later load in the passing version, held.

Read before the verdict: src/schedule.py:1-80, src/wan/plan.py:1-76, src/wan/rope.py:1-28, src/wan/layer.py:1-80, src/common/lanes.py:1-60, src/common/stream.py:1-36, src/common/arena.py:1-34, lib/concourse/tile_rust.pyi:845-904.
